# Will this change to a Trainium2 kernel pass its check?

The kernel runs 4 model parts in a row (lintf, samvit, mingru, tinystar) on the 8 cores of one Trainium2 chip. It is written with Tile and Bass and kept as a source tree under src/, which a build step joins into one file. The check builds it, runs it in the instruction-level simulator with the race detector on, and compares the outputs with a reference. The source before the change passes.

## The change

~~~diff
--- a/src/common/act.py
+++ b/src/common/act.py
@@ -4,8 +4,10 @@
     nc.vector.tensor_scalar(out=low, in0=z, scalar1=0.0, scalar2=None, op0=ALU.min)
     nc.scalar.activation(out=up, in_=low, func=ACT.Exp)
     nc.vector.scalar_tensor_tensor(out=out, in0=z, scalar=0.0, in1=up, op0=ALU.max, op1=ALU.add)
-def twice_silu(env, out, z, turn):
-    nc = env.nc
-    nc.scalar.activation(out=turn, in_=z, func=ACT.Tanh, scale=0.5)
-    nc.vector.scalar_tensor_tensor(out=out, in0=turn, scalar=1.0, in1=z, op0=ALU.add, op1=ALU.mult)
+def gelu(env, out, z):
+    return env.nc.scalar.activation(out=out, in_=z, func=ACT.Gelu_apprx_tanh)
+def half_tanh(env, out, z):
+    return env.nc.scalar.activation(out=out, in_=z, func=ACT.Tanh, scale=0.5)
+def twice_silu_of(env, out, z, turn):
+    return env.nc.vector.scalar_tensor_tensor(out=out, in0=turn, scalar=1.0, in1=z, op0=ALU.add, op1=ALU.mult)
 
--- a/src/common/env.py
+++ b/src/common/env.py
@@ -10,6 +10,7 @@
     const: Any = None
     ex: Any = None
     stream: Any = None
+    pipeline: Any = None
     shared: Any = None
     vectors_used: int = 0
     split: Any = None
--- a/src/common/mm.py
+++ b/src/common/mm.py
@@ -1,10 +1,9 @@
 from src.common.types import ALU
 def contract(env, out, steps, opened=False, last=True):
-    done = []
     for i, (lhs, rhs) in enumerate(steps):
         start, stop = not opened and i == 0, last and i == len(steps) - 1
-        done.append(env.nc.tensor.matmul(out, lhsT=lhs, rhs=rhs, start=start, stop=stop))
-    return done[0]
+        done = env.nc.tensor.matmul(out, lhsT=lhs, rhs=rhs, start=start, stop=stop)
+    return done
 def add_rows(env, out, x, late=False):
     n = x.shape[0]
     env.nc.tensor.matmul(
@@ -25,7 +24,8 @@
         cols = slice((first + i) * 128, (first + i + 1) * 128)
         steps = [(weight[:, k, cols], moving(k)) for k in range(kt)]
         out = ps[:, i, :].rearrange("p (s r) -> p s r", s=halves) if halves > 1 else ps[:, i, :]
-        contract(env, out, steps, opened=True, last=i == blocks - 1)
+        done = contract(env, out, steps, opened=True, last=i == blocks - 1)
+    return done
 def warm(env, bank, n, width=512):
     ps = env.arena.bank(bank, [128, width])
     ident = env.const.ident
--- /dev/null
+++ b/src/common/pipeline.py
@@ -0,0 +1,30 @@
+class Round:
+    def __init__(self, first, work, second):
+        self.first, self.work, self.second = first, work, second
+class Pipeline:
+    def __init__(self, env):
+        self.env = env
+        self.made, self.ready, self.closed = (env.tc.alloc_semaphore(n) for n in ("made", "ready", "closed"))
+        self.inner = {by: env.tc.alloc_semaphore("by_" + by) for by in ("act", "dve")}
+    def run(self, rounds, products, works, reads):
+        tc, pe = self.env.tc, self.env.nc.tensor
+        done = {(self.ready, len(rounds)): works + products, (self.closed, 1): works + products + reads}
+        done[(self.made, len(rounds))] = []
+        steps = dict.fromkeys(self.inner, 0)
+        def step(by, instruction, to):
+            steps[by] += 1
+            instruction.then_inc(self.inner[by], 1)
+            to.wait_ge(self.inner[by], steps[by])
+        with tc.tile_critical(done=done):
+            last = None
+            for j, one in enumerate(rounds):
+                one.first().then_inc(self.made, 1)
+                one.work(lambda engine, n=j + 1: engine.wait_ge(self.made, n), step).then_inc(self.ready, 1)
+                if j:
+                    pe.wait_ge(self.ready, j)
+                    rounds[j - 1].second()
+            pe.wait_ge(self.ready, len(rounds))
+            last = rounds[-1].second()
+            last.then_inc(self.closed, 1)
+            done |= {(self.inner[by], n): [] for by, n in steps.items() if n}
+
--- a/src/common/types.py
+++ b/src/common/types.py
@@ -17,6 +17,8 @@
 PAIR = "hbm"
 def size_of(dtype):
     return 4 if dtype == F32 else 2
+def whole_of(tiles):
+    return [tile[:] for tile in tiles]
 def whole(handle):
     return handle[tuple(slice(None) for _ in handle.shape)]
 
--- a/src/lintf/mlp.py
+++ b/src/lintf/mlp.py
@@ -1,7 +1,9 @@
+from src.common.act import gelu
 from src.common.mm import add_rows, columns_of, contract, split_rows
 from src.common.norms import layer_norm
+from src.common.pipeline import Round
 from src.common.turn import normed_columns
-from src.common.types import ACT, P
+from src.common.types import P, whole_of
 from src.lintf import config as c
 def open_banks(env, plan):
     plan.ps_up = [env.arena.bank(bank, [P, c.CHUNK, c.ROWS]) for bank in c.BANKS["up"]]
@@ -18,20 +20,24 @@
     open_banks(env, plan)
     plan.x1 = split_rows(env, plan.t, "x1", plan.ps_o[:], 0, c.D)
 def mlp(env, plan):
-    nc = env.nc
     hid = plan.t.tile("hid", [P, c.HT, c.ROWS])
-    def down(j):
-        steps = [(hid[:, j * c.CHUNK + i, :], plan.down[j][:, i, :]) for i in range(c.CHUNK)]
-        contract(env, plan.ps_y[:], steps, opened=True, last=j == len(plan.down) - 1)
-    for j, ps in enumerate(plan.ps_up):
-        columns_of(env, ps, plan.up, lambda k: plan.hm[:, k, :], first=j * c.CHUNK)
-        nc.scalar.activation(out=hid[:, j * c.CHUNK : (j + 1) * c.CHUNK, :], in_=ps[:], func=ACT.Gelu_apprx_tanh)
-        if j:
-            down(j - 1)
-        else:
-            for part in plan.x1:
+    def one(j, ps):
+        blocks = slice(j * c.CHUNK, (j + 1) * c.CHUNK)
+        def first():
+            return columns_of(env, ps, plan.up, lambda k: plan.hm[:, k, :], first=blocks.start)
+        def work(start, _):
+            start(env.nc.scalar)
+            return gelu(env, hid[:, blocks, :], ps[:])
+        def second():
+            for part in () if j else plan.x1:
                 add_rows(env, plan.ps_y[:], part[:])
-    down(len(plan.ps_up) - 1)
+            steps = [(hid[:, blocks.start + i, :], plan.down[j][:, i, :]) for i in range(c.CHUNK)]
+            return contract(env, plan.ps_y[:], steps, opened=True, last=j == len(plan.down) - 1)
+        return Round(first, work, second)
+    reads = [plan.hm, plan.up, *plan.down, *plan.x1, env.const.ident]
+    env.pipeline.run(
+        [one(j, ps) for j, ps in enumerate(plan.ps_up)], whole_of([*plan.ps_up, plan.ps_y]), whole_of([hid]), whole_of(reads)
+    )
 def round_out(env, plan):
     env.nc.scalar.copy(out=env.y0[:], in_=plan.ps_y[:])
 
--- a/src/mingru/gates.py
+++ b/src/mingru/gates.py
@@ -1,4 +1,4 @@
-from src.common.act import twice_silu
+from src.common.act import half_tanh, twice_silu_of
 from src.common.mm import contract
 from src.common.norms import rms_norm
 from src.common.turn import normed_columns
@@ -44,7 +44,9 @@
     nc.vector.tensor_tensor_scan(
         out=plan.trail[:], data0=plan.keep[:], data1=plan.feed[:], initial=0.0, op0=ALU.mult, op1=ALU.add
     )
-    twice_silu(env, plan.side[:], ps["y"][:], t.tile("gate", row, F32)[:])
+    gate = t.tile("gate", row, F32)
+    half_tanh(env, gate[:], ps["y"][:])
+    twice_silu_of(env, plan.side[:], ps["y"][:], gate[:])
 def recur(env, plan):
     slots = env.shared["mg_slots"]
     for first, n, at in c.PARTS:
--- a/src/mingru/mlp.py
+++ b/src/mingru/mlp.py
@@ -1,8 +1,9 @@
-from src.common.act import twice_silu
+from src.common.act import half_tanh, twice_silu_of
 from src.common.mm import add_rows, contract, split_rows
 from src.common.norms import rms_norm
+from src.common.pipeline import Round
 from src.common.turn import normed_columns
-from src.common.types import ALU, F32, P
+from src.common.types import ALU, F32, P, whole_of
 from src.mingru import config as c
 def open_projection(env, plan):
     plan.ps_o = env.arena.bank(c.BANKS["o"], [c.SLOT, c.D])
@@ -19,26 +20,38 @@
     plan.x1 = split_rows(env, t, "x1", plan.ps_o[:], 0, c.D)
     hid = t.tile("hid", [P, c.HT, c.SLOT])
     shape = [P, c.GROUP, c.SLOT]
-    for j in range(c.HT // c.GROUP):
-        both = []
-        for name, weight in (("gate", plan.gate), ("up", plan.up)):
-            ps = env.arena.bank(c.BANKS[name][j], shape)
-            for i in range(c.GROUP):
-                m = j * c.GROUP + i
-                steps = [(weight[:, k, m * P : (m + 1) * P], h[:, k, :]) for k in range(c.KT)]
-                contract(env, ps[:, i, :], steps)
-            both.append(ps)
-        twice = t.tile(f"twice{j}", shape, F32)
-        twice_silu(env, twice[:], both[0][:], t.tile(f"turn{j}", shape, F32)[:])
-        nc.vector.scalar_tensor_tensor(
-            out=hid[:, j * c.GROUP : (j + 1) * c.GROUP, :], in0=twice[:], scalar=0.5, in1=both[1][:],
-            op0=ALU.mult, op1=ALU.mult,
-        )
     y = plan.ps_y = env.arena.bank(c.BANKS["down"], [c.SLOT, c.D])
-    for i, part in enumerate(plan.x1):
-        ident = env.const.ident[0 : c.SLOT, 0 : c.SLOT]
-        nc.tensor.matmul(y[:], lhsT=ident, rhs=part[:], start=i == 0, stop=False)
-    contract(env, y[:], [(hid[:, m, :], plan.down[m // c.GROUP][:, m % c.GROUP, :]) for m in range(c.HT)], opened=True)
+    groups = range(c.HT // c.GROUP)
+    ps = {(n, j): env.arena.bank(c.BANKS[n][j], shape) for j in groups for n in ("gate", "up")}
+    scratch = {(n, j): t.tile(f"{n}{j}", shape, F32) for j in groups for n in ("twice", "turn")}
+    def one(j):
+        def first():
+            for name, weight in (("gate", plan.gate), ("up", plan.up)):
+                for i in range(c.GROUP):
+                    m = j * c.GROUP + i
+                    steps = [(weight[:, k, m * P : (m + 1) * P], h[:, k, :]) for k in range(c.KT)]
+                    done = contract(env, ps[name, j][:, i, :], steps)
+            return done
+        def work(start, step):
+            turn, twice = scratch["turn", j], scratch["twice", j]
+            start(nc.scalar)
+            step("act", half_tanh(env, turn[:], ps["gate", j][:]), nc.vector)
+            step("dve", twice_silu_of(env, twice[:], ps["gate", j][:], turn[:]), nc.vector)
+            return nc.vector.scalar_tensor_tensor(
+                out=hid[:, j * c.GROUP : (j + 1) * c.GROUP, :], in0=twice[:], scalar=0.5, in1=ps["up", j][:],
+                op0=ALU.mult, op1=ALU.mult,
+            )
+        def second():
+            ident = env.const.ident[0 : c.SLOT, 0 : c.SLOT]
+            for i, part in () if j else enumerate(plan.x1):
+                nc.tensor.matmul(y[:], lhsT=ident, rhs=part[:], start=i == 0, stop=False)
+            steps = [(hid[:, j * c.GROUP + i, :], plan.down[j][:, i, :]) for i in range(c.GROUP)]
+            return contract(env, y[:], steps, opened=True, last=j == groups[-1])
+        return Round(first, work, second)
+    reads = [h, plan.gate, plan.up, *plan.down, *plan.x1, env.const.ident]
+    env.pipeline.run(
+        [one(j) for j in groups], whole_of([*ps.values(), y]), whole_of([hid, *scratch.values()]), whole_of(reads)
+    )
 def round_out(env, plan):
     env.nc.scalar.copy(out=env.y2[:], in_=plan.ps_y[:])
 def send_out(env, plan):
--- a/src/samvit/mlp.py
+++ b/src/samvit/mlp.py
@@ -1,7 +1,9 @@
+from src.common.act import gelu
 from src.common.mm import add_rows, columns_of, contract, split_rows
 from src.common.norms import layer_norm
+from src.common.pipeline import Round
 from src.common.turn import normed_columns
-from src.common.types import ACT, P
+from src.common.types import P, whole_of
 from src.samvit import config as c
 OWN, OTHER = slice(0, c.ROWS), slice(c.ROWS, 2 * c.ROWS)
 def open_pair_sums(env, plan, banks, bias):
@@ -9,10 +11,11 @@
     for ps, (a, _) in zip(out, c.WIDE):
         plan.vec.open_rows(ps[:], bias, a, half=True)
     return out
-def send_sums(env, plan, sums, name, steps_of):
+def send_sums(env, plan, sums, name, steps_of=None):
     sent, plan.got = plan.t.tile("sent_" + name, [P, c.D]), env.shared["sv_" + name]
     for i, (ps, (a, z)) in enumerate(zip(sums, c.WIDE)):
-        contract(env, ps[:], steps_of(a, z), opened=True)
+        if steps_of:
+            contract(env, ps[:], steps_of(a, z), opened=True)
         last = (env.nc.vector.tensor_copy if i else env.nc.scalar.copy)(out=sent[OTHER, a:z], in_=ps[OTHER, :])
     env.ex.swap(plan.got[:], sent[OTHER, :])
     return last
@@ -40,17 +43,27 @@
         plan.vec.open_columns(ps[:], "b_up", j * c.CHUNK)
     plan.ps_y = open_pair_sums(env, plan, c.BANKS["y"], "b_down")
 def mlp(env, plan):
-    nc, t = env.nc, plan.t
-    hid = t.tile("hid", [P, c.HT, P])
-    for j, ps in enumerate(plan.ps_up):
-        columns_of(env, ps, plan.up, lambda k: plan.hm[:, :, k, :], first=j * c.CHUNK, halves=2)
-        nc.scalar.activation(out=hid[:, j * c.CHUNK : (j + 1) * c.CHUNK, :], in_=ps[:], func=ACT.Gelu_apprx_tanh)
-    def steps(a, z):
-        return [(hid[:, m, :], plan.down[m // c.CHUNK][:, m % c.CHUNK, a:z]) for m in range(c.HT)]
-    for ps, (a, z) in zip(plan.ps_y, c.WIDE):
-        for part in plan.x1:
-            add_rows(env, ps[OWN, :], part[:, a:z])
-    return send_sums(env, plan, plan.ps_y, "y", steps)
+    hid = plan.t.tile("hid", [P, c.HT, P])
+    def one(j, ps):
+        blocks = slice(j * c.CHUNK, (j + 1) * c.CHUNK)
+        def first():
+            return columns_of(env, ps, plan.up, lambda k: plan.hm[:, :, k, :], first=blocks.start, halves=2)
+        def work(start, _):
+            start(env.nc.scalar)
+            return gelu(env, hid[:, blocks, :], ps[:])
+        def second():
+            for y, (a, z) in zip(plan.ps_y, c.WIDE):
+                for part in () if j else plan.x1:
+                    add_rows(env, y[OWN, :], part[:, a:z])
+                steps = [(hid[:, blocks.start + i, :], plan.down[j][:, i, a:z]) for i in range(c.CHUNK)]
+                done = contract(env, y[:], steps, opened=True, last=j == c.CHUNKS - 1)
+            return done
+        return Round(first, work, second)
+    reads = [plan.hm, plan.up, *plan.down, *plan.x1, env.const.ident]
+    env.pipeline.run(
+        [one(j, ps) for j, ps in enumerate(plan.ps_up)], whole_of([*plan.ps_up, *plan.ps_y]), whole_of([hid]), whole_of(reads)
+    )
+    return send_sums(env, plan, plan.ps_y, "y")
 def finish(env, plan):
     for ps, (a, z) in zip(plan.ps_y, c.WIDE):
         add_rows(env, ps[OWN, :], plan.got[:, a:z], late=True)
--- a/src/schedule.py
+++ b/src/schedule.py
@@ -3,6 +3,7 @@
 from src.common.handover import Handover
 from src.common.mm import warm
 from src.common.order import by_hand, load_table
+from src.common.pipeline import Pipeline
 from src.common.stream import Stream
 from src.common.types import ACT, P
 from src.lintf import config as lf
@@ -59,7 +60,7 @@
     env.split = {}
     with by_hand(env), env.tc.collective(replica_groups=GROUP, shared_outs=env.shared.remote(), sems=SLOTS) as cc:
         env.ex = Exchange(env, cc)
-        env.stream = Stream(env, 8)
+        env.stream, env.pipeline = Stream(env, 8), Pipeline(env)
         a, b, g, d = Lintf(env), Samvit(env), Mingru(env), Tinystar(env)
         lintf(env, a, b, g, d)
         samvit(env, a, b, g, d)
--- a/src/tinystar/mlp.py
+++ b/src/tinystar/mlp.py
@@ -1,7 +1,9 @@
+from src.common.act import gelu
 from src.common.mm import add_rows, contract
 from src.common.norms import layer_norm
+from src.common.pipeline import Round
 from src.common.turn import normed_columns
-from src.common.types import ACT, ALU, F32, P
+from src.common.types import ALU, F32, P, whole_of
 from src.tinystar import config as c
 def open_projection(env, plan):
     plan.ps_o = [env.arena.bank(bank, [c.ROWS, z - a]) for bank, (a, z) in zip(c.BANKS["o"], c.WIDE)]
@@ -26,18 +28,27 @@
     for first, ps in parts:
         env.nc.scalar.copy(out=plan.x1[:, first : first + ps.shape[1]], in_=ps)
 def mlp(env, plan):
-    nc, t, w, ps = env.nc, plan.t, plan.weights, plan.ps_up
-    for m in range(c.HT):
-        cols = slice(m * P, (m + 1) * P)
-        out = ps[:, m, :].rearrange("p (r t) -> p r t", t=c.ROWS)
-        steps = [(w["w_up"][:, k, cols], plan.hm[:, :, k * c.ROWS : (k + 1) * c.ROWS]) for k in range(c.KT)]
-        contract(env, out, steps, opened=True, last=m == c.HT - 1)
-    hid = t.tile("hid", [P, c.HT, c.TOTAL])
-    nc.scalar.activation(out=hid[:], in_=ps[:], func=ACT.Gelu_apprx_tanh)
-    part = t.tile("part", [c.TOTAL, c.D])
-    for i, (a, z) in enumerate(c.WIDE):
-        ps = env.arena.bank(c.BANKS["part"][i], [c.TOTAL, z - a])
-        contract(env, ps[:], [(hid[:, m, :], w["w_down"][:, m, a:z]) for m in range(c.HT)])
+    nc, t, w, up = env.nc, plan.t, plan.weights, plan.ps_up
+    hid, part = t.tile("hid", [P, c.HT, c.TOTAL]), t.tile("part", [c.TOTAL, c.D])
+    sums = [env.arena.bank(bank, [c.TOTAL, z - a]) for bank, (a, z) in zip(c.BANKS["part"], c.WIDE)]
+    def first():
+        for m in range(c.HT):
+            cols = slice(m * P, (m + 1) * P)
+            out = up[:, m, :].rearrange("p (r t) -> p r t", t=c.ROWS)
+            steps = [(w["w_up"][:, k, cols], plan.hm[:, :, k * c.ROWS : (k + 1) * c.ROWS]) for k in range(c.KT)]
+            done = contract(env, out, steps, opened=True, last=m == c.HT - 1)
+        return done
+    def work(start, _):
+        start(nc.scalar)
+        return gelu(env, hid[:], up[:])
+    def second():
+        for ps, (a, z) in zip(sums, c.WIDE):
+            done = contract(env, ps[:], [(hid[:, m, :], w["w_down"][:, m, a:z]) for m in range(c.HT)])
+        return done
+    env.pipeline.run(
+        [Round(first, work, second)], whole_of([up, *sums]), whole_of([hid]), whole_of([plan.hm, w["w_up"], w["w_down"]])
+    )
+    for i, (ps, (a, z)) in enumerate(zip(sums, c.WIDE)):
         (nc.vector.tensor_copy if i else nc.scalar.copy)(out=part[:, a:z], in_=ps[:])
     plan.parts = env.shared["ts_parts"]
     env.ex.scatter_all(plan.parts[:], part[:], "R (S t) f -> S (R t) f")
~~~

## Review

The change adds a tile_critical block with manual semaphores shared by four networks. Which lines in src/ define or use tile_critical, semaphores, the order table and by_hand?

~~~text
$ grep -rnE 'tile_critical|semaphore|by_hand|load_table|wait_ge|then_inc|tc\.[a-z_]+\(|priority' src
src/main.py:9:        sbuf = stack.enter_context(tc.sbuf_pool(name="arena", bufs=1))
src/main.py:10:        psum = stack.enter_context(tc.psum_pool(name="banks", bufs=1))
src/schedule.py:5:from src.common.order import by_hand, load_table
src/schedule.py:60:    with by_hand(env), env.tc.collective(replica_groups=GROUP, shared_outs=env.shared.remote(), sems=SLOTS) as cc:
src/schedule.py:75:    load_table(env, ACT.Exp)
src/schedule.py:98:    load_table(env, ACT.Gelu_apprx_tanh)
src/schedule.py:111:    load_table(env, ACT.Exp)
src/schedule.py:123:    load_table(env, ACT.Gelu_apprx_tanh)
src/schedule.py:154:    load_table(env, ACT.Exp)
src/schedule.py:169:    load_table(env, ACT.Gelu_apprx_tanh)
src/common/stream.py:8:        self.ring = [env.tc.alloc_semaphore(f"stream{i}") for i in range(ring)]
src/common/stream.py:12:        vectors = tc.alloc_semaphore(f"vectors{self.sections}")
src/common/stream.py:14:        with tc.tile_critical(done=done) as section:
src/common/stream.py:17:                    queue.dma_start(out=dst, in_=src).then_inc(vectors, 16)
src/common/stream.py:23:                    queue.wait_ge(self.ring[slot], counts[slot])
src/common/stream.py:24:                queue.dma_start(out=dst, in_=src, max_dma_last_dim=RUN).then_inc(self.ring[slot], 16)
src/common/order.py:4:def by_hand(env):
src/common/order.py:5:    return env.tc.manual_schedule(engines={PE, DVE, ACTE, POOL, SP})
src/common/order.py:6:def load_table(env, func):
src/common/order.py:10:    env.tc.add_manual_dep(later, earlier.ins.name, WAIT, reason="order by hand")
~~~

The grep showed that tile_critical occurs in src/ in src/common/stream.py alone, at line 14, and that src/common/order.py sets a manual schedule. The hazards are reuse of made, ready, closed across sections, a pipeline read before its stream arrives, and scheduling order. In what order does src/schedule.py place the sections, and what runs in between?

~~~text
$ cat -n src/schedule.py | sed -n '1,80p'
1	from src.common.consts import Consts
2	from src.common.exchange import GROUP, Exchange
3	from src.common.handover import Handover
4	from src.common.mm import warm
5	from src.common.order import by_hand, load_table
6	from src.common.stream import Stream
7	from src.common.types import ACT, P
8	from src.lintf import config as lf
9	from src.lintf import mix as lf_mix
10	from src.lintf import mlp as lf_mlp
11	from src.lintf import out as lf_out
12	from src.lintf import qkv as lf_qkv
13	from src.lintf import state as lf_state
14	from src.lintf.plan import Plan as Lintf
15	from src.mingru import config as mg
16	from src.mingru import gates as mg_gates
17	from src.mingru import mlp as mg_mlp
18	from src.mingru.plan import Plan as Mingru
19	from src.samvit import attn as sv_attn
20	from src.samvit import config as sv
21	from src.samvit import mlp as sv_mlp
22	from src.samvit import qkv as sv_qkv
23	from src.samvit.plan import Plan as Samvit
24	from src.tinystar import attn as ts_attn
25	from src.tinystar import cache as ts_cache
26	from src.tinystar import config as ts
27	from src.tinystar import mlp as ts_mlp
28	from src.tinystar import qkv as ts_qkv
29	from src.tinystar.plan import Plan as Tinystar
30	SLOTS = 17
31	def shards():
32	    return {**lf.SHARDS, **sv.SHARDS, **mg.SHARDS, **ts.SHARDS}
33	def hand_over(env):
34	    h = env.shared = Handover(env)
35	    h.receive("lf_slices", [P, lf.STATE])
36	    h.receive("lf_total", [P, lf.STATE])
37	    h.receive("sv_ha", [P, 2, sv.KT, sv.ROWS])
38	    h.receive("sv_o", [sv.ROWS, sv.D])
39	    h.receive("sv_hm", [P, 2, sv.KT, sv.ROWS])
40	    h.receive("sv_y", [sv.ROWS, sv.D])
41	    h.receive("mg_h", [P, 8, mg.KT * mg.BLOCK])
42	    h.receive("mg_x", [mg.SLOT, mg.D], clear=True)
43	    h.receive("mg_g", [P, 8, mg.SLOT])
44	    h.receive("ts_h", [P, 8, ts.KT * ts.ROWS])
45	    h.receive("ts_parts", [ts.TOTAL, ts.D])
46	    h.receive("ts_out", [ts.TOTAL, ts.D])
47	    h.receive_dram("lf_out", [lf.POSITIONS, lf.D])
48	    h.receive_dram("sv_out", [sv.POSITIONS, sv.D])
49	    h.receive_dram("mg_out", [mg.ROWS, mg.D])
50	    h.keep("sv_bias", [P, sv.HEADS, 2, sv.ROWS])
51	    h.keep("sv_q", [P, sv.PAIRS, 2, sv.WINDOW], clear=True)
52	    h.keep("mg_slots", [P, 8, mg.SLOT], clear=True)
53	    h.keep("ts_q", [P, ts.DUOS, ts.LANES], clear=True)
54	    env.y0 = h.keep("y0", [lf.ROWS, lf.D])
55	    env.y1 = h.keep("y1", [sv.ROWS, sv.D])
56	    env.y2 = h.keep("y2", [mg.SLOT, mg.D])
57	def run(env):
58	    hand_over(env)
59	    env.split = {}
60	    with by_hand(env), env.tc.collective(replica_groups=GROUP, shared_outs=env.shared.remote(), sems=SLOTS) as cc:
61	        env.ex = Exchange(env, cc)
62	        env.stream = Stream(env, 8)
63	        a, b, g, d = Lintf(env), Samvit(env), Mingru(env), Tinystar(env)
64	        lintf(env, a, b, g, d)
65	        samvit(env, a, b, g, d)
66	def lintf(env, a, b, g, d):
67	    nc, stream = env.nc, env.stream
68	    a.first.clear()
69	    a.load_x(env)
70	    stream.run(a.first.loads)
71	    stream.run(a.attention_loads(env, ("w_k", "w_v", "w_q", "w_o")) + a.up_loads(env))
72	    env.const = Consts(env, ts.ROWS)
73	    for p in (a, b, d):
74	        p.vec.clear()
75	    load_table(env, ACT.Exp)
76	    stream.run(a.vec.loads + b.vec.loads)
77	    a.clear(env)
78	    warm(env, 6, 8)
79	    a.first.widen()
80	    lf_qkv.normed(env, a)
~~~

The grep left open how the later half of src/schedule.py interleaves the sections of the networks. Which calls stand around each mlp call from line 81 on?

~~~text
$ cat -n src/schedule.py | sed -n '81,160p'
81	    lf_qkv.open_banks(env, a)
82	    lf_qkv.keys_values(env, a)
83	    lf_state.part(env, a)
84	    lf_state.scatter(env, a)
85	    env.const.later(env)
86	    g.vec.clear()
87	    warm(env, 3, 8)
88	    sent = lf_state.gather(env, a)
89	    stream.run(a.down_loads(env), after=sent)
90	    b.load_bias(env)
91	    stream.run(b.attention_loads(env))
92	    stream.run(g.vec.loads + d.vec.loads, queue=nc.scalar)
93	    lf_qkv.queries(env, a)
94	    lf_mix.open_bank(env, a)
95	    lf_state.spread(env, a)
96	    lf_mix.mix(env, a)
97	    lf_mix.project(env, a)
98	    load_table(env, ACT.Gelu_apprx_tanh)
99	    a.vec.widen()
100	    warm(env, 6, 8)
101	    lf_mlp.normed(env, a)
102	    lf_mlp.mlp(env, a)
103	def samvit(env, a, b, g, d):
104	    stream = env.stream
105	    g.place_weights(env)
106	    b.vec.turn(sv.BANKS["vec"])
107	    last = sv_qkv.normed(env, b, a.ps_y[0 : sv.ROWS, :])
108	    lf_mlp.round_out(env, a)
109	    down, small, mlp = b.down_loads(env), g.loads(env), g.mlp_loads(env)
110	    stream.run(b.up_loads(env) + down[:3] + d.cache_loads(env, "k_past"), after=last)
111	    load_table(env, ACT.Exp)
112	    sv_qkv.open_banks(env, b)
113	    sv_attn.open_scores(env, b)
114	    warm(env, 3, 6)
115	    sv_qkv.heads(env, b)
116	    sv_attn.scores(env, b)
117	    sv_attn.weights(env, b)
118	    sv_mlp.open_projection(env, b)
119	    sv_attn.mix(env, b)
120	    last = sv_mlp.project(env, b)
121	    d.place_last(env)
122	    stream.run(small[:-2], after=last)
123	    load_table(env, ACT.Gelu_apprx_tanh)
124	    last = sv_mlp.share_normed(env, b)
125	    stream.run(down[3:] + small[-2:] + mlp[:1], after=last)
126	    sv_mlp.open_banks(env, b)
127	    warm(env, 3, 8)
128	    sv_mlp.mlp(env, b)
129	    sv_mlp.finish(env, b)
130	    mingru(env, a, b, g, d, mlp)
131	def mingru(env, a, b, g, d, mlp):
132	    stream = env.stream
133	    g.vec.turn(mg.BANKS["vec"])
134	    g.vec.widen()
135	    mg_gates.share_rows(env, g, b.ps_y[0][0 : mg.BLOCK, :])
136	    sv_mlp.round_out(env, b)
137	    mg_gates.hand_rows(env, g)
138	    ts_cache.turn_keys(env, d, (0, 1))
139	    mg_gates.gates(env, g)
140	    sent = mg_gates.recur(env, g)
141	    stream.run(mlp[1:], after=sent)
142	    stream.run(d.loads(env, ("w_q", "w_k", "w_v")) + d.cache_loads(env, "v_past") + d.loads(env, ("w_o", "w_up", "w_down")))
143	    ts_cache.turn_keys(env, d, (2, 3))
144	    d.vec.turn(ts.BANKS["vec"])
145	    d.vec.widen()
146	    mg_mlp.open_projection(env, g)
147	    mg_mlp.project(env, g)
148	    ts_cache.turn_keys(env, d, (4, 5))
149	    mg_mlp.mlp(env, g)
150	    tinystar(env, a, b, g, d)
151	def tinystar(env, a, b, g, d):
152	    ts_qkv.normed(env, d, g.ps_y[0 : ts.ROWS, :])
153	    mg_mlp.round_out(env, g)
154	    load_table(env, ACT.Exp)
155	    lf_out.send_out(env, a)
156	    sv_mlp.send_out(env, b)
157	    mg_mlp.send_out(env, g)
158	    ts_qkv.open_banks(env, d)
159	    ts_qkv.queries(env, d)
160	    ts_qkv.new_entries(env, d)
~~~

The earlier grep showed tile_critical taking a done argument. Where does lib/ define tile_critical and its semaphores?

~~~text
$ grep -rnE 'tile_critical|def alloc_semaphore|critical' lib/concourse
(library or docs, not printed)
~~~

The schedule placed the mlp calls of lintf, samvit and mingru between hand-ordered calls (src/schedule.py lines 102, 128, 149), and the grep on lib/concourse pointed to lib/concourse/tile_rust.pyi line 849 for the section and line 734 for allocation. What do the rules there say of done?

~~~text
$ cat -n lib/concourse/tile_rust.pyi | sed -n '845,920p'
(library or docs, not printed)
~~~

Lines 849 to 855 of the stub showed the signature of tile_critical alone, without any rule for done. Where in docs/ are the rules for done and for semaphore counts after a section?

~~~text
$ grep -rnE 'done=|done\b.*(semaphore|value|count)|tile_critical' docs
(library or docs, not printed)
~~~

The grep pointed to docs/trainium-docs/programming-models/02-tile.md lines 118 to 160 for done. Do these lines let sections share a semaphore when wait_ge values start at the entry, and what must the body and the key list guarantee?

~~~text
$ cat -n docs/trainium-docs/programming-models/02-tile.md | sed -n '116,168p'
(library or docs, not printed)
~~~

Lines 147 and 157 of docs/trainium-docs/programming-models/02-tile.md showed that counts start from the entry, so made, ready and closed may serve several sections. Hazards named: banks of mingru now open at once, tiles missing from done, and the kernel's own duties. What duties follow at line 168?

~~~text
$ cat -n docs/trainium-docs/programming-models/02-tile.md | sed -n '168,192p'
(library or docs, not printed)
~~~

For the bank hazard: which banks, groups and counts do the four configs set?

~~~text
$ grep -rnE '^ *"[a-z_]+": *[\[(0-9]|BANKS = |GROUP = |CHUNK|^HT|^KT|HT,|WIDE =|def bank|def tile|alloc_.*_at|^SLOT|^ROWS|^D =' src
src/main.py:7:def tile_stack_lintf_samvit_mingru_tinystar_kernel(tc, ins, outs):
src/tinystar/config.py:3:ROWS, TOTAL = 12, 96
src/tinystar/config.py:7:PAST, MAIN, CHUNKS, REST = 704, 5, 6, 64
src/tinystar/config.py:14:WIDE = ((0, 512), (512, 768))
src/tinystar/config.py:22:BANKS = dict(
src/tinystar/mlp.py:16:    plan.ps_up = env.arena.bank(c.BANKS["up"], [P, c.HT, c.TOTAL])
src/tinystar/mlp.py:35:    hid = t.tile("hid", [P, c.HT, c.TOTAL])
src/tinystar/attn.py:16:    plan.pt = t.tile("pt", [P, c.CHUNKS, c.DUOS * c.LANES])
src/tinystar/attn.py:28:        turned = env.arena.bank(c.BANKS["pt"][i], [P, c.CHUNKS, rows], BF16)
src/tinystar/attn.py:29:        for j in range(c.CHUNKS):
src/tinystar/attn.py:33:        last = c.CHUNKS - 1
src/tinystar/attn.py:42:        for j in range(c.CHUNKS):
src/tinystar/plan.py:23:        self.weights["w_down"] = last.tile("w_down", [P, c.HT, c.D])
src/samvit/config.py:9:HID, HT, CHUNK, CHUNKS = 1536, 12, 4, 3
src/samvit/config.py:13:WIDE = ((0, 512), (512, 768))
src/samvit/config.py:20:BANKS = dict(
src/samvit/mlp.py:38:    plan.ps_up = [env.arena.bank(bank, [P, c.CHUNK, P]) for bank in c.BANKS["up"]]
src/samvit/mlp.py:40:        plan.vec.open_columns(ps[:], "b_up", j * c.CHUNK)
src/samvit/mlp.py:44:    hid = t.tile("hid", [P, c.HT, P])
src/samvit/mlp.py:46:        columns_of(env, ps, plan.up, lambda k: plan.hm[:, :, k, :], first=j * c.CHUNK, halves=2)
src/samvit/mlp.py:47:        nc.scalar.activation(out=hid[:, j * c.CHUNK : (j + 1) * c.CHUNK, :], in_=ps[:], func=ACT.Gelu_apprx_tanh)
src/samvit/mlp.py:49:        return [(hid[:, m, :], plan.down[m // c.CHUNK][:, m % c.CHUNK, a:z]) for m in range(c.HT)]
src/samvit/plan.py:15:        self.down = [self.w.tile(f"down{j}", [P, c.CHUNK, c.D]) for j in range(c.CHUNKS)]
src/samvit/plan.py:27:            out += pieces(tile, down[:, j * c.CHUNK : (j + 1) * c.CHUNK, :], 2)
src/schedule.py:30:SLOTS = 17
src/common/arena.py:4:BANKS = 8
src/common/arena.py:35:    def tile(self, name, shape, dtype=BF16):
src/common/arena.py:46:    def bank(self, first, shape, dtype=F32):
src/common/exchange.py:3:GROUP = [list(range(CORES))]
src/mingru/config.py:3:ROWS, BLOCK, BLOCKS = 320, 64, 5
src/mingru/config.py:9:HID, HT, GROUP = 1536, 12, 6
src/mingru/config.py:16:BANKS = dict(vec=3, turn_a=(3, 7), f=4, u=5, y=6, o=6, turn_m=(2, 3), gate=(4, 0), up=(5, 1), down=6)
src/mingru/mlp.py:20:    hid = t.tile("hid", [P, c.HT, c.SLOT])
src/lintf/config.py:3:ROWS = 128
src/lintf/config.py:7:HID, HT, CHUNK = 2048, 16, 4
src/lintf/config.py:14:BANKS = dict(
src/lintf/mlp.py:7:    plan.ps_up = [env.arena.bank(bank, [P, c.CHUNK, c.ROWS]) for bank in c.BANKS["up"]]
src/lintf/mlp.py:10:        plan.vec.open_columns(ps[:], "b_mup", j * c.CHUNK)
src/lintf/mlp.py:22:    hid = plan.t.tile("hid", [P, c.HT, c.ROWS])
src/lintf/mlp.py:24:        steps = [(hid[:, j * c.CHUNK + i, :], plan.down[j][:, i, :]) for i in range(c.CHUNK)]
(44 lines in all)
~~~

Duties 1 and 2 showed that body order is by the kernel's own waits and done must be true. src/mingru/config.py line 16 gives gate (4, 0), up (5, 1), down 6. How does src/common/arena.py place tiles and banks?

~~~text
$ cat -n src/common/arena.py | sed -n '1,75p'
1	from src.common.types import BF16, F32, P, size_of
2	KB = 1024
3	BANK = 2 * KB
4	BANKS = 8
5	ALIGN = 32
6	LIMIT = 207 * KB
7	SIZES = (
8	    ("const", 3 * KB),
9	    ("vectors", 3 * KB),
10	    ("work", 24 * KB),
11	    ("shared", 30 * KB),
12	    ("cache", 26912),
13	    ("weights_a", 48 * KB),
14	    ("weights_b", 54 * KB + 512),
15	    ("weights_c", 16 * KB + 512),
16	)
17	def _zones():
18	    zones, at = {}, 0
19	    for name, size in SIZES:
20	        zones[name] = (at, size)
21	        at += size
22	    assert at <= LIMIT, at
23	    return zones
24	ZONES = _zones()
25	def bytes_of(shape, dtype):
26	    n = size_of(dtype)
27	    for extent in shape[1:]:
28	        n *= extent
29	    return n
30	class Tenant:
31	    def __init__(self, arena, zone, name):
32	        self.arena, self.zone, self.name = arena, zone, name
33	        self.start, self.size = ZONES[zone]
34	        self.used = 0
35	    def tile(self, name, shape, dtype=BF16):
36	        at = self.used
37	        self.used += -(-bytes_of(shape, dtype) // ALIGN) * ALIGN
38	        assert self.used <= self.size, f"{self.zone}: {self.name}.{name} ends at {self.used} of {self.size}"
39	        return self.arena.sbuf.tile(list(shape), dtype, name=f"{self.name}_{name}", offset=self.start + at)
40	class Arena:
41	    def __init__(self, sbuf, psum):
42	        self.sbuf, self.psum = sbuf, psum
43	        self._serial = 0
44	    def tenant(self, zone, name):
45	        return Tenant(self, zone, name)
46	    def bank(self, first, shape, dtype=F32):
47	        assert shape[0] <= P and first * BANK + bytes_of(shape, dtype) <= BANKS * BANK, (first, shape)
48	        self._serial += 1
49	        return self.psum.tile(list(shape), dtype, name=f"bank{first}_{self._serial}", offset=first * BANK)
~~~

Which numbers stand in the dictionary that opens at src/tinystar/config.py line 22?

~~~text
$ grep -rnE '^ +[a-z_0-9]+=[(\[0-9]|^(HID|SLOT|D|KT|HT|HEADS|ROWS|BANKS|[A-Z_]+)\b.* = |[A-Z_]+ = |Region|region|def pieces' src/tinystar/config.py
2:PREFIX = "tinystar_"
3:ROWS, TOTAL = 12, 96
4:SRC, D, KT = 512, 768, 6
5:HEADS, E = 12, 64
6:DUOS = ROWS // 2
7:PAST, MAIN, CHUNKS, REST = 704, 5, 6, 64
8:KEYS = PAST + 1
9:LANES = 32
10:SCALE = 0.125
11:HID, HT = 384, 3
12:EPS = 1e-5
13:STATS, REPEAT = ((0, 0, 256), (0, 256, 512)), 0
14:WIDE = ((0, 512), (512, 768))
15:SHARDS = {
19:VECTORS = dict(
20:    rows=("b_k", "b_v", "b_q", "b_o", "b_up", "b_down"), runs=(("g_a", 1), ("b_a", 1), ("g_m", 1), ("b_m", 1)), twice=("b_k",)
22:BANKS = dict(
23:    vec=3, cache=(7, 3), turn_a=(2, 7), q=(3, 4), new=5, turn_q=6, s=(0, 2), pt=(4, 5), mix=7, o=(0, 1), turn_m=(2, 7),
24:    up=3, part=(4, 5), y=(6, 0),
~~~

src/tinystar/config.py lines 23 and 24 gave up=3, part=(4, 5), and src/common/arena.py line 49 gives each bank a fixed offset; the lintf and samvit dictionaries were not shown. Are hm, h, up, gate and down whole tiles?

~~~text
$ grep -rnE 'earlier|later\b|WAIT|func\b.*table|\.hm\b|\bh = |self\.(up|gate|down|w)\b|up=\(|y=\(|Dependency|InstLoad|load_act|def receive|def normed_columns|priority|^SLOT|, SLOT' src
src/tinystar/config.py:24:    up=3, part=(4, 5), y=(6, 0),
src/tinystar/mlp.py:23:    plan.hm = env.shared["ts_h"]
src/tinystar/mlp.py:24:    env.ex.gather_all(plan.hm[:], own[:].rearrange("p k t -> p (k t)"), "R p f -> S p R f")
src/tinystar/mlp.py:33:        steps = [(w["w_up"][:, k, cols], plan.hm[:, :, k * c.ROWS : (k + 1) * c.ROWS]) for k in range(c.KT)]
src/tinystar/qkv.py:15:    plan.h = plan.t.tile("h", [P, c.KT, c.ROWS])
src/samvit/config.py:21:    vec=0, turn_a=(0, 7), k=1, v=2, q=4, s=(5, 6), pt=(7, 0), mix=1, o=(2, 3), turn_m=(7, 0), up=(4, 5, 6), y=(1, 0),
src/samvit/mlp.py:31:    plan.hm = env.shared["sv_hm"]
src/samvit/mlp.py:32:    last = normed_columns(env, c.BANKS["turn_m"], xn, lambda k: plan.hm[:, 0, k, :], plan.vec, "g_m", "b_m", c.KT)
src/samvit/mlp.py:33:    env.ex.swap(plan.hm[:, 1, :, :], plan.hm[:, 0, :, :])
src/samvit/mlp.py:46:        columns_of(env, ps, plan.up, lambda k: plan.hm[:, :, k, :], first=j * c.CHUNK, halves=2)
src/samvit/plan.py:8:        self.w = env.arena.tenant("weights_b", "sv")
src/samvit/plan.py:12:        self.weights = {name: self.w.tile(name, own) for name in ("w_k", "w_v", "w_q")}
src/samvit/plan.py:13:        self.weights["w_o"] = self.w.tile("w_o", [P, c.PAIRS, c.D])
src/samvit/plan.py:14:        self.up = self.w.tile("up", [P, c.KT, c.HID])
src/samvit/plan.py:15:        self.down = [self.w.tile(f"down{j}", [P, c.CHUNK, c.D]) for j in range(c.CHUNKS)]
src/samvit/plan.py:23:        return pieces(self.up, by_rows(whole(env.ins[c.PREFIX + "w_up"])), 6)
src/samvit/plan.py:26:        for j, tile in enumerate(self.down):
src/samvit/qkv.py:17:    plan.h = env.shared["sv_ha"]
src/schedule.py:30:SLOTS = 17
src/schedule.py:34:    h = env.shared = Handover(env)
src/schedule.py:85:    env.const.later(env)
src/common/turn.py:17:def normed_columns(env, banks, xn, out_of, vec, gain, bias, blocks, again=(), runs=False):
src/common/handover.py:5:    def receive(self, name, shape, clear=False):
src/common/handover.py:9:    def receive_dram(self, name, shape):
src/common/order.py:3:WAIT = mybir.DependencyInfo(mybir.DependencyClass.Sync, mybir.DependencyReason.DATA)
src/common/order.py:9:def follow(env, later, earlier):
src/common/order.py:10:    env.tc.add_manual_dep(later, earlier.ins.name, WAIT, reason="order by hand")
src/common/consts.py:22:    def later(self, env):
src/mingru/gates.py:11:    plan.h = env.shared["mg_h"]
src/mingru/config.py:7:REST_AT, SLOT = 32, 60
src/mingru/config.py:16:BANKS = dict(vec=3, turn_a=(3, 7), f=4, u=5, y=6, o=6, turn_m=(2, 3), gate=(4, 0), up=(5, 1), down=6)
src/mingru/mlp.py:17:    h = t.tile("hm", [P, c.KT, c.SLOT])
src/mingru/plan.py:10:        self.w = env.arena.tenant("weights_a", "mg")
src/mingru/plan.py:11:        self.weights = {name: self.w.tile(name, [P, c.KT, P]) for name in ("w_f", "w_u", "w_y")}
src/mingru/plan.py:12:        self.weights["w_o"] = self.w.tile("w_o", [P, c.CHANNELS // P, c.D])
src/mingru/plan.py:13:        self.gate, self.up = (self.w.tile(name, [P, c.KT, c.HID]) for name in ("gate", "up"))
src/mingru/plan.py:14:        self.down = [self.w.tile(f"down{j}", [P, c.GROUP, c.D]) for j in range(c.HT // c.GROUP)]
src/mingru/plan.py:23:        out = pieces(self.gate, by_runs(get("w_mgate"))) + pieces(self.up, by_runs(get("w_mup")))
src/mingru/plan.py:25:        for j, tile in enumerate(self.down):
src/lintf/config.py:16:    up=(2, 3, 4, 5), y=6,
(50 lines in all)
~~~

The last grep showed that follow (src/common/order.py lines 9 and 10) adds a Sync dependency, and that up, gate and down of samvit and mingru are whole tiles. It did not show follow's callers, any user of contract's return, or load_table's body. Those stay open. Does the check accept the changed kernel?

## Verdict

1. Four MLPs move from Tile's waits into done= sections with kernel semaphores. 2. Counts: by 02-tile.md lines 147 and 157, values are counted from the entry of each section, and an increment is held back while the section before has not reached its full count; line 174 excepts increments from other cores, and the pipeline has none. So sharing made, ready and closed is taken as sound. 3. Body waits: made precedes ACT's read of PSUM; in mingru DVE waits for by_act, and so transitively for made, then for by_dve. PE waits for ready j before second of round j-1. The last increments on PE and on ACT or DVE cover the listed tiles. 4. Banks: mingru opens 4, 0, 5, 1 and 6 together, which are distinct; samvit has up (4, 5, 6) and y (1, 0), lintf up (2, 3, 4, 5) and y 6, tinystar up 3 and part (4, 5). arena.py line 49 fixes offsets. Bank 6 is retaken in mingru after split_rows has read ps_o. The scratch keeps its order, so SBUF offsets hold. 5. Cycle: weights stream in sections traced earlier, so PE likely waits for nothing behind itself. 6. Open, and the heaviest risk: contract now returns its last matmul instead of its first. A caller that gives the result to follow as the later instruction would lose a wait; as the earlier one it would wait longer. This is likely harmless. load_table's body is open too. The outcome is a pass.

Forecast: passes.

## The check

~~~text
tile_stack_lintf_samvit_mingru_tinystar.py: 40 modules, 1603 lines
Relative error of output 0 in the simulator: 2.725e-03
Relative error of output 1 in the simulator: 3.810e-03
Relative error of output 2 in the simulator: 4.899e-03
Relative error of output 3 in the simulator: 5.425e-03
1 passed
~~~

## What the pass rests on

The run passed with relative errors of 2.725e-03 to 5.425e-03, which answers that the kernel is accepted. In src/common/pipeline.py of the change, PE waits for ready at len(rounds) before the last second. Does the kernel fail once that wait alone is taken away?

In a done= body Tile adds no waits between instructions, so the wait of PE for ready at len(rounds) is the guard between the last write of hid by ACT (DVE in mingru) and the matmuls of the last second, which read hid. Without it PE goes on after round len(rounds)-1 and can read the last blocks of hid before or while they are written. The lintf section comes first, so the failure should come there, between the ACT write of hid by gelu and the PE read, as a race found by the race detector.

~~~diff
--- a/src/common/pipeline.py
+++ b/src/common/pipeline.py
@@ -23,7 +23,6 @@
                 if j:
                     pe.wait_ge(self.ready, j)
                     rounds[j - 1].second()
-            pe.wait_ge(self.ready, len(rounds))
             last = rounds[-1].second()
             last.then_inc(self.closed, 1)
             done |= {(self.inner[by], n): [] for by, n in steps.items() if n}
~~~

Data race: the build should accept the kernel, and the race detector likely raises RaceCondition on the hid tile of lintf, written by ACT and read by a PE matmul of the last round.

~~~text
tile_stack_lintf_samvit_mingru_tinystar.py: 40 modules, 1602 lines
E   concourse.bass_interp.WorkerRaceCondition: Worker process crashed during simulation: 1 (exit code 1), 2 (exit code 1), 3 (exit code 1), 4 (exit code 1), 5 (exit code 1), 6 (exit code 1), 7 (exit code 1), 8 (exit code 1)
E   Worker 1 raised bass_rust.RaceCondition: Single-core race (core 0)
E   READ(lf_hid_1536) without proper synchronization with prior op WRITE(lf_hid_1536) which is Activation instruction #37, but this READ is only synchronized with Activation instructions through #36.
E   Prior Instruction I-1622 : ACT Activation wait:S[PE_88]>=95 out=[dt.bfloat16@lf_hid_1536_set+1536:[[2048, 128], [1, 512]]] in=[dt.float32@bank5_22_1522_set:[[512, 128], [1, 512]], 0, 1, 0] func=ActivationFunctionType.Gelu_apprx_tanh  update:S[ready]++1 layer=timed_kernel
E   Current Instruction I-1628 :  PE Matmult wait:S[stream0]>=32 out=[dt.float32@bank6_23_1523_set:[[512, 128], [1, 512]]] in=[dt.bfloat16@lf_down3_142_set:[[2048, 128], [1, 512]], dt.bfloat16@lf_hid_1536_set+1536:[[2048, 128], [1, 128]]] start_tensor_calc=False stop_tensor_calc=False tile_size=(128, 128) tile_position=(0, 0)  layer=timed_kernel
E   Prior WRITE AP: PhysicalAccessPattern(ap=[[2048, 128], [1, 512]], offset=1536, dtype=dt.bfloat16, dynamic_ap_info=None, memref='lf_hid_1536', memsetref='lf_hid_1536_set', shape_register=None, bass_ap=None)
E   Current READ AP: PhysicalAccessPattern(ap=[[2048, 128], [1, 128]], offset=1536, dtype=dt.bfloat16, dynamic_ap_info=None, memref='lf_hid_1536', memsetref='lf_hid_1536_set', shape_register=None, bass_ap=None)
E   Shadow view of prior WRITE:408
E   Shadow view of current READ:414
E   Prior Instruction Traceback:
E     File "test_sim_stack_lintf_samvit_mingru_tinystar.py", line 1161, in test_tile_stack_lintf_samvit_mingru_tinystar
E       _rtest()
E     File "test_sim_stack_lintf_samvit_mingru_tinystar.py", line 867, in test_tile_stack_lintf_samvit_mingru_tinystar
E       _ret = tile_stack_lintf_samvit_mingru_tinystar_kernel(tc, ins, outs)
E     File "src/main.py:12, in tile_stack_lintf_samvit_mingru_tinystar_kernel
E       schedule__run(env)
E     File "src/schedule.py:65, in schedule__run
E       schedule__lintf(env, a, b, g, d)
E     File "src/schedule.py:103, in schedule__lintf
E       lintf_mlp__mlp(env, a)
E     File "src/lintf/mlp.py:38, in lintf_mlp__mlp
E       env.pipeline.run(
E     File "src/common/pipeline.py:22, in run
E       one.work(lambda engine, n=j + 1: engine.wait_ge(self.made, n), step).then_inc(self.ready, 1)
E     File "src/lintf/mlp.py:30, in work
E       return common_act__gelu(env, hid[:, blocks, :], ps[:])
E     File "src/common/act.py:8, in common_act__gelu
E       return env.nc.scalar.activation(out=out, in_=z, func=common_types__ACT.Gelu_apprx_tanh)
E   Current Instruction Traceback:
E     File "test_sim_stack_lintf_samvit_mingru_tinystar.py", line 1161, in test_tile_stack_lintf_samvit_mingru_tinystar
E       _rtest()
E     File "test_sim_stack_lintf_samvit_mingru_tinystar.py", line 867, in test_tile_stack_lintf_samvit_mingru_tinystar
E       _ret = tile_stack_lintf_samvit_mingru_tinystar_kernel(tc, ins, outs)
E     File "src/main.py:12, in tile_stack_lintf_samvit_mingru_tinystar_kernel
E       schedule__run(env)
E     File "src/schedule.py:65, in schedule__run
E       schedule__lintf(env, a, b, g, d)
E     File "src/schedule.py:103, in schedule__lintf
E       lintf_mlp__mlp(env, a)
E     File "src/lintf/mlp.py:38, in lintf_mlp__mlp
...
E     File "src/common/mm.py:5, in common_mm__contract
E       done = env.nc.tensor.matmul(out, lhsT=lhs, rhs=rhs, start=start, stop=stop)
E   caused by RuntimeError: in instruction I-1628: OpDebugInfo(OpDebugInfoData { op_name: None, tensorizer_id: None, filename: Some("tile_stack_lintf_samvit_mingru_tinystar.py"), lineno: Some(260), bass_funcname: Some("common_mm__contract"), kernel_name: Some("test_tile_stack_lintf_samvit_mingru_tinystar:timed_kernel"), 
E   (The other workers' errors are in this exception's `raised`, and on stderr.)
1 failed
~~~

## Why

In src/common/pipeline.py, the last instruction of each round's work increments ready, and PE waits for ready at len(rounds) before the last second, whose matmuls read the tile hid. With that one wait removed, the run ended in WorkerRaceCondition: worker 1 reported the PE matmul I-1628 reading lf_hid_1536 from offset 1536 without proper synchronization with the ACT Gelu write I-1622, which increments ready. The runs show the need for this wait only by that reported race, in lintf. They do not isolate the waits for made, by_act and by_dve, the key closed, the banks, or the new return value of contract. In these runs, the kernel passed where the down matmuls on the last blocks of hid were ordered behind the instruction that wrote them, and failed where that order was missing.

Read before the verdict: src/schedule.py:1-80, src/schedule.py:81-160, lib/concourse/tile_rust.pyi:845-920, docs/trainium-docs/programming-models/02-tile.md:116-168, docs/trainium-docs/programming-models/02-tile.md:168-192, src/common/arena.py:1-75.
